# Will this change to a Trainium2 kernel pass its check?

The kernel runs 3 model parts in a row (persimmon, moonl, qwen317) on the 8 cores of one Trainium2 chip. It is written with Tile and Bass and kept as a source tree under src/, which a build step joins into one file. The check builds it, runs it in the instruction-level simulator with the race detector on, and compares the outputs with a reference. The source before the change passes.

## The change

~~~diff
--- a/src/common/tables.py
+++ b/src/common/tables.py
@@ -6,12 +6,14 @@
 OUT_OF_SIGHT = -1e30
 SEL = 80
 SWAP = 2 * P + 2 * SEL + 16
+OWN = SWAP + P
 def load(job):
-    table = np.zeros((P, 3 * P + 2 * SEL + 16), np.float32)
+    table = np.zeros((P, OWN + 48), np.float32)
     table[:, :P] = np.eye(P)
     table[:, P : 2 * P] = np.where(np.arange(P)[:, None] >= np.arange(P)[None, :], 0.0, OUT_OF_SIGHT)
     table[np.arange(P), 2 * P + SEL + np.arange(P) % 16] = 1.0
     table[np.arange(P), SWAP + (np.arange(P) ^ 32)] = 1.0
+    table[:48, OWN:], table[48, OWN:] = np.eye(48), 1.0
     source = job.nc.inline_tensor(table, name="tables")
     batch = Batch(job, job.act, "tables_landed")
     batch.load(job.mem.table32[:], source[:, :])
@@ -26,6 +28,8 @@
 def adder(job, tile, rows):
     start = 2 * P + SEL - 16 * tile
     return job.mem.table16[:, start : start + rows]
+def own(job, rows):
+    return job.mem.table16[:49, OWN : OWN + rows]
 def swap(job):
     return job.mem.table16[:, SWAP : SWAP + P]
 def vectors(job, names):
--- a/src/moonl/attention.py
+++ b/src/moonl/attention.py
@@ -1,23 +1,23 @@
 from concourse import mybir
 from src.common.attend import Attention
 from src.common.order import hold
-from src.moonl.config import HEADS, TURNED, VALUE
+from src.moonl.config import HEADS, VALUE
 class View:
     prefix, heads, chunks, chunks_a_step = "m_", HEADS, 3, 2
     dve_copies = True
     def __init__(self, job, marks):
-        self.mem, self.marks = job.mem, marks
+        self.job, self.mem, self.marks = job, job.mem, marks
         m = job.mem
-        self.operands = [m.qnT, m.knT, m.qrT, m.krT], [m.v2], [m.wo2]
+        self.operands = [m.qnT, m.knT, m.qrz, m.krT], [m.v2], [m.wo2]
         self.out_marks = (job.wo2_ready,)
     def score_marks(self, tile):
         upto = slice(0, tile + 1)
-        return [self.marks["qn"][tile], self.marks["qr"][tile], *self.marks["kn"][upto], *self.marks["kr"][upto]]
+        return [self.marks["qn"][tile], self.marks["qr"][tile], self.job.qr_cleared, *self.marks["kn"][upto], *self.marks["kr"][upto]]
     def score_terms(self, head, tile, keys):
-        m, part = self.mem, slice(TURNED * head, TURNED * head + TURNED)
+        m = self.mem
         flat = lambda t: t.rearrange("p t i -> p (t i)")
         plain = (m.qnT[:, head, tile, :], flat(m.knT[:, head])[:, keys])
-        return [plain, (m.qrT[part, tile, :], flat(m.krT[part])[:, keys])]
+        return [plain, (m.qrz[:, head, tile, :], flat(m.krT[:])[:, keys])]
     def value_marks(self, tile):
         return self.marks["v"][: tile + 1]
     def values(self, head, block):
--- a/src/moonl/plan.py
+++ b/src/moonl/plan.py
@@ -50,7 +50,7 @@
     put("own_angles", (48, 2, 2, 32), BF16, 210848, (1, 7))
     put("angles2", (128, 2, 5, 32), BF16, 211104, (1, 7))
     put("odd_flag", (128, 1), F32, 211744, (0, 8))
-    put("qrT", (128, 5, 128), BF16, 122880, (7, 8))
+    put("qrz", (128, 2, 5, 128), BF16, 122880, (7, 8))
     put("wide_angles", (128, 2, 5, 128), BF16, 176896, (5, 7))
     put("latp", (128, 3, 5, 128), BF16, 173056, (7, 7))
     put("qt", (128, 384), F32, 135424, (7, 7))
@@ -63,7 +63,7 @@
     for t in range(5):
         put(f"leaf{t}", (128, 1536), BF16, 90112 + 3072 * (t - 3) if t > 2 else 139264 + 3072 * t, (10, 11) if t > 2 else (11, 11))
     for i in range(2):
-        put(f"turn2_{i}", (128, 5, 128), F32, 124160 + 2560 * i, (7, 7))
+        put(f"turn2_{i}", (128, 5, 128), F32, 125440 + 2560 * i, (7, 7))
         put(f"silu{i}", (128, 384), F32, 162816 + 8192 * i, (9, 10))
 def load_projections(job, after):
     m, ins, load = job.mem, job.ins, job.stream.load
--- a/src/moonl/project.py
+++ b/src/moonl/project.py
@@ -1,7 +1,7 @@
 from concourse import mybir
 from src.common.order import hold
 from src.common.tables import swap
-from src.moonl.config import BLOCKS, HALVES, HEADS, LATENT_BLOCKS, PLAIN, SCALE, TILES
+from src.moonl.config import BLOCKS, HALVES, HEADS, LATENT_BLOCKS, PLAIN, SCALE, TILES, TURNED
 Op, Act = mybir.AluOpType, mybir.ActivationFunctionType
 def widen_angles(job):
     m, pool = job.mem, job.pool
@@ -22,6 +22,12 @@
         hold(act, job.P.tick(last), *after)
         src = bank.b16[:, : 128 * TILES].rearrange("p (t i) -> p t i", t=TILES)
         bank.free = job.turn2_ready = job.A.tick(act.activation(table[:], src, Act.Copy, scale=SCALE))
+    job.touch(m.qrz)
+    hold(job.pool, *after, job.G.last())
+    for h in range(HEADS):
+        other = slice(TURNED - TURNED * h, 2 * TURNED - TURNED * h)
+        job.qr_cleared = job.G.tick(job.pool.memset(m.qrz[other, h], 0.0))
+        hold(job.pool, job.qr_cleared)
 class Projection:
     def __init__(self, job):
         m = job.mem
@@ -46,7 +52,7 @@
         source = lambda k: tokens[:, :, k, :]
         by_core = lambda ap: ap.rearrange("p (r t i) -> p r t i", r=8, t=len(tiles))
         by_tile = lambda ap: ap.rearrange("p t (r i) -> p r t i", r=8)
-        job.touch(m.wq2, m.qnT, m.qrT, m.table16, m.turn2_0, m.turn2_1, m.qraw, m.qt, m.qx)
+        job.touch(m.wq2, m.qnT, m.qrz, m.table16, m.turn2_0, m.turn2_1, m.qraw, m.qt, m.qx)
         hold(pe, *job.wq2_marks)
         raw = m.qraw[:, :width]
         bank, full = self.columns(half, lambda k: m.wq2[:, k, 256:], BLOCKS, source)
@@ -69,7 +75,10 @@
         hold(dve, done)
         swapped.free = V.tick(dve.tensor_tensor(m.qx[:, :width], swapped.f32[:, :width], flat(m.turn2_1), Op.mult))
         hold(dve, swapped.free)
-        self.turned = V.tick(dve.tensor_tensor(flat(m.qrT), m.qt[:, :width], m.qx[:, :width], Op.add))
+        for h in range(HEADS):
+            rows = slice(TURNED * h, TURNED * h + TURNED)
+            dst = m.qrz[rows, h, part, :].rearrange("p t c -> p (t c)")
+            self.turned = V.tick(dve.tensor_tensor(dst, m.qt[rows, :width], m.qx[rows, :width], Op.add))
         self.note("qr", half, self.turned)
         return full
     def arrange(self, half):
--- a/src/persimmon/attention.py
+++ b/src/persimmon/attention.py
@@ -5,14 +5,12 @@
     dve_copies = False
     def __init__(self, job):
         self.job, self.mem = job, job.mem
-        self.operands = [job.mem.qkT], [job.mem.v], [job.mem.wo]
+        self.operands = [job.mem.qz, job.mem.kT], [job.mem.v], [job.mem.wo]
         self.out_marks = job.wo_marks
     def score_marks(self, tile):
-        return self.job.qkT_marks[: tile + 1]
+        return [self.job.q_cleared, *self.job.qkT_marks[: tile + 1]]
     def score_terms(self, head, tile, keys):
-        rows, pair = slice(HEAD * (head % 2), HEAD * (head % 2) + HEAD), head // 2
-        qkT = self.mem.qkT
-        return [(qkT[rows, pair, 128 * tile : 128 * tile + 128], qkT[rows, 2 + pair, keys])]
+        return [(self.mem.qz[:, head, 128 * tile : 128 * tile + 128], self.mem.kT[:, head // 2, keys])]
     def value_marks(self, tile):
         return self.job.v_marks[: tile + 1]
     def values(self, head, block):
--- a/src/persimmon/middle.py
+++ b/src/persimmon/middle.py
@@ -3,7 +3,8 @@
 from src.common.fold import fold
 from src.common.norms import layer_stats, part_stats
 from src.common.order import hold
-from src.common.tables import adder, column
+from src.common.tables import column
+from src.common.tables import own as own_selection
 from src.persimmon.config import BLOCKS, EPS
 Op = mybir.AluOpType
 PIECES = ((0, (0, 1), slice(0, 32)), (0, (2,), slice(32, 48)), (1, (0, 1, 2), slice(0, 48)))
@@ -15,14 +16,16 @@
 def sum_rows(job, group, own, banks, chunks, by_act=False):
     m = job.mem
     rows, res, received, part = tensors(job, group)
-    job.touch(res, m.x2 if by_act and group else rows, m.ones, m.bias_rows)
-    hold(job.pe, job.bias_row_marks[0], job.ones_ready)
+    job.touch(res)
     if by_act:
-        hold(job.pe, *own, job.x2_mark)
-        by_act = (adder(job, 2, 48)[:16, :], m.x2) if group else (job.ident[:32, :32], rows[:32, :])
+        job.touch(m.base0)
+        hold(job.pe, *job.base_marks)
+        bias, by_act = None, (own_selection(job, part.stop), m.base0)
     else:
+        job.touch(rows, m.ones, m.bias_rows)
+        hold(job.pe, job.bias_row_marks[0], job.ones_ready)
         hold(job.dve, *own)
-    bias = m.ones[0:1, :], m.bias_rows[0:1, :]
+        bias = m.ones[0:1, :], m.bias_rows[0:1, :]
     marks, read = fold(job, received, part.stop, chunks, banks, rows, res, bias, part.start, by_act)
     job.result([tile for _, tile in received], [read])
     return marks
--- a/src/persimmon/mlp.py
+++ b/src/persimmon/mlp.py
@@ -36,8 +36,8 @@
         return full
 def down(job, tile, out, banks, wait, chunks=range(WIDTH // 512)):
     m = job.mem
-    job.touch(m.hidT, m.wdn)
+    job.touch(m.hidT, m.wdn0, m.wdn1)
     rows = lambda k: m.hidT[:, k, tile, :]
-    weights = lambda k, cut: m.wdn[:, k, cut]
+    weights = lambda k, cut: m.wdn1[:, k - 2, cut] if k > 1 else m.wdn0[:, k, cut]
     return partial_sums(job, banks, rows, HIDDEN_BLOCKS, weights, chunks, out, wait)
 
--- a/src/persimmon/opening.py
+++ b/src/persimmon/opening.py
@@ -2,7 +2,7 @@
 from src.common.stream import Batch
 from src.persimmon import norm_in, plan
 from src.persimmon.qkv import project
-from src.persimmon.rotate import Rotation, spread_rows
+from src.persimmon.rotate import Rotation, clear, spread_rows
 from src.persimmon.rotate import tables as turn_tables
 class Opening:
     def __init__(self, job):
@@ -24,6 +24,7 @@
         job.act.preload_act_table_set("natural_log_exp_and_others")
         norms.constants(job)
         job.v_marks, job.qkT_marks = [None] * 6, [None] * 6
+        clear(job)
         self.rotation, self.sets, self.full, self.flipped = Rotation(job), {}, {}, {}
     def norm(self, half):
         job, m = self.job, self.mem
@@ -73,6 +74,6 @@
         tables.columns(self.job, self.mem.banks[6])
     def close(self):
         plan.load_bias_rows(self.job, [self.sets[5].summed, self.sets[5].ready])
-        plan.load_x2(self.job, [self.full[5]])
+        plan.load_base(self.job, [self.full[5]])
         self.job.result([self.mem.hT], [self.full[5]])
 
--- a/src/persimmon/plan.py
+++ b/src/persimmon/plan.py
@@ -20,9 +20,11 @@
         put(f"recv{i}", (128, 2048), BF16, 4096 * i, (1, 11))
     put("wqkv", (128, 3, 16, 256), BF16, 49152, (0, 0))
     put("wup", (128, 16, 1024), BF16, 73728, (0, 4))
-    put("wdn", (128, 8, 2048), BF16, 106496, (0, 6))
+    put("wdn0", (128, 2, 2048), BF16, 106496, (3, 6))
+    put("wdn1", (128, 6, 2048), BF16, 114688, (0, 6))
+    put("qz", (128, 4, 768), BF16, 106496, (0, 2))
     put("wo", (128, 2, 2048), BF16, 139264, (0, 2))
-    put("qkT", (128, 4, 768), BF16, 147456, (1, 2))
+    put("kT", (128, 2, 768), BF16, 147456, (1, 2))
     put("v", (128, 6, 256), BF16, 153600, (0, 2))
     put("hidT", (128, 8, 6, 128), BF16, 139264, (3, 6))
     for i in range(2):
@@ -42,9 +44,9 @@
     put("qkv_bias", (128, 768), BF16, 195072, (0.5, 0.5))
     put("normed0", (48, 2048), BF16, 147456, (0, 0))
     put("normed1", (48, 2048), BF16, 173056, (0, 0))
-    put("table32", (128, 560), F32, 181248, (0, 0))
-    put("vec_rows", (128, 128), BF16, 183488, (0, 0))
-    put("x2", (16, 2048), BF16, 49152, (1, 2))
+    put("table32", (128, 608), F32, 181248, (0, 0))
+    put("vec_rows", (128, 128), BF16, 186048, (0, 0))
+    put("base0", (49, 2048), BF16, 49152, (1, 2))
     put("res0", (48, 2048), F32, 156672, (1, 5))
     put("res1", (48, 2048), F32, 164864, (1, 7))
     for i in range(2):
@@ -61,8 +63,8 @@
     put("rows1", (48, 2048), BF16, 200704, (0, 11))
     for t, at in enumerate((98304, 102400, 173056, 177152, 24576, 28672)):
         put(f"page{t}", (128, 2048), BF16, at, (9, 9) if t < 2 else (10, 10))
-    put("table16", (128, 560), BF16, 204800, (0, 11))
-    put("vec_cols", (128, 128), F32, 205920, (0, 11))
+    put("table16", (128, 608), BF16, 204800, (0, 11))
+    put("vec_cols", (128, 128), F32, 212032, (0, 11))
     put("bias_rows", (33, 2048), BF16, 206432, (1, 7))
     put("ones", (33, 128), BF16, 211776, (0, 7))
     put("room", (128, 32), F32, 210528, (0, 11))
@@ -90,20 +92,27 @@
         angles.load(m.angles[:, j], ins[f"persimmon_{n}"].rearrange("(t p) c -> p t c", p=128))
 def load_weights(job, after):
     m, ins, load = job.mem, job.ins, job.stream.load
-    job.touch(m.wo, m.wup, m.wdn)
+    job.touch(m.wo, m.wup, m.wdn1)
     wo = ins["persimmon_w_o"].rearrange("(k p) c -> p k c", p=128)
     job.wo_marks = [load(m.wo[:, k, :], wo[:, k, :], after) for k in range(2)]
     wup = ins["persimmon_w_up"].rearrange("(k p) c -> p k c", p=128)
     job.wup_marks = [load(m.wup[:, 4 * k : 4 * k + 4, :], wup[:, 4 * k : 4 * k + 4, :]) for k in range(4)]
     wdn = ins["persimmon_w_down"].rearrange("(k p) c -> p k c", p=128)
-    job.wdn_marks = [load(m.wdn[:, 2 * k : 2 * k + 2, :], wdn[:, 2 * k : 2 * k + 2, :]) for k in range(4)]
+    job.wdn_marks = [load(m.wdn1[:, 2 * k - 2 : 2 * k, :], wdn[:, 2 * k : 2 * k + 2, :]) for k in range(1, 4)]
+def load_down_rest(job, after):
+    job.touch(job.mem.wdn0)
+    wdn = job.ins["persimmon_w_down"].rearrange("(k p) c -> p k c", p=128)
+    job.wdn_marks.append(job.stream.load(job.mem.wdn0[:], wdn[:, :2, :], after))
 def load_own_rows(job, half, j, batch):
     rows, first = getattr(job.mem, f"rows{half}"), job.rank if batch.engine is job.sp else job.rank_on_act
     row = first * 16 + 128 * (3 * half + j)
     batch.load(rows[16 * j : 16 * j + 16, :], job.ins["persimmon_x"][bass.ds(row, 16), :])
-def load_x2(job, after):
-    job.touch(job.mem.x2)
-    job.x2_mark = job.stream.load(job.mem.x2[:], job.ins["persimmon_x"][bass.ds(job.rank * 16 + 256, 16), :], after)
+def load_base(job, after):
+    m, ins = job.mem, job.ins
+    job.touch(m.base0)
+    sources = [ins["persimmon_x"][bass.ds(job.rank * 16 + 128 * t, 16), :] for t in range(3)]
+    sources.append(ins["persimmon_b_o"].rearrange("(o c) -> o c", o=1))
+    job.base_marks = [job.stream.load(m.base0[16 * t : 16 * t + s.shape[0], :], s, after) for t, s in enumerate(sources)]
 def load_bias_rows(job, after):
     job.touch(job.mem.bias_rows)
     job.bias_row_marks = []
--- a/src/persimmon/rotate.py
+++ b/src/persimmon/rotate.py
@@ -38,6 +38,13 @@
             hold(pool, last)
             last = G.tick(pool.tensor_scalar(m.turn_a[:, :, j, :], m.turn_a[:, :, j, :], scale, None, Op.mult))
     job.turn_ready = last
+def clear(job):
+    m = job.mem
+    job.touch(m.qz)
+    for half in range(2):
+        other = slice(64 - 64 * half, 128 - 64 * half)
+        job.q_cleared = job.G.tick(job.pool.memset(m.qz[other, half::2, :], 0.0))
+        hold(job.pool, job.q_cleared)
 class Scratch:
     def __init__(self, m, i):
         self.qk, self.turned, self.squares = (getattr(m, f"{n}{i}") for n in ("qk", "turned", "squares"))
@@ -85,13 +92,17 @@
         s.ready = job.V.tick(dve.tensor_tensor(out, s.turned[:], spread, Op.mult))
     def flip(self, t, s, bank):
         job, m, pe = self.job, self.job.mem, self.job.pe
-        job.touch(m.qkT, m.table16, bank.pair, s.qkr)
+        job.touch(m.qz, m.kT, m.table16, bank.pair, s.qkr)
         hold(pe, s.ready, bank.free)
         for j in range(4):
             last = pe.transpose(bank.b16[:, 128 * j : 128 * j + 128], s.qkr[:, 128 * j : 128 * j + 128], job.ident)
         s.flipped = job.P.tick(last)
         hold(job.act, s.flipped)
         src = bank.b16[:, :512].rearrange("p (j i) -> p j i", j=4)
-        bank.free = job.A.tick(job.act.activation(m.qkT[:, :, 128 * t : 128 * t + 128], src, Act.Copy))
+        cut = slice(128 * t, 128 * t + 128)
+        for half in range(2):
+            part = slice(64 * half, 64 * half + 64)
+            job.act.activation(m.qz[part, half::2, cut], src[part, 0:2, :], Act.Copy)
+        bank.free = job.A.tick(job.act.activation(m.kT[:, :, cut], src[:, 2:4, :], Act.Copy))
         job.qkT_marks[t] = bank.free
 
--- a/src/schedule.py
+++ b/src/schedule.py
@@ -14,6 +14,7 @@
     buffers += m.numbered("recv", range(6)) + m.numbered("page", range(6)) + m.numbered("leaf", range(5))
     buffers += m.numbered("group", range(3)) + [m.splits]
     def begun(mark):
+        persimmon_plan.load_down_rest(job, [mark])
         moonl_plan.load_projections(job, [mark])
     def raised(mark):
         moonl_plan.load_gate_up(job, [mark])
~~~

## Review

Nothing has been read yet; the diff adds, resizes or moves persimmon tiles (qz, kT, wdn0, wdn1, base0, table16, vec_cols) and moonl tiles (qrz, turn2). Which byte ranges and lifetimes does src/persimmon/plan.py give to every tile near these?

~~~text
$ cat -n src/persimmon/plan.py | sed -n '1,80p'
1	import concourse.bass as bass
2	from src.common import attend
3	from src.common.arena import BF16, F32
4	EIGHT = ("core_a", "core_b", "hbm")
5	SHARDS = {
6	    **{f"persimmon_w_{n}": (None, EIGHT) for n in ("q", "k", "v", "up")},
7	    **{f"persimmon_b_{n}": (EIGHT,) for n in ("q", "k", "v", "up")},
8	    **{f"persimmon_w_{n}": (EIGHT, None) for n in ("o", "down")},
9	}
10	VECTORS = [f"persimmon_{n}" for n in ("g_m", "b_m", "b_up")]
11	def place(mem):
12	    put = mem.place
13	    put("first0", (128, 8, 16, 48), BF16, 0, (0, 0))
14	    put("first1", (128, 8, 16, 48), BF16, 12288, (0, 0))
15	    put("gathered0", (128, 8, 16, 32), BF16, 24576, (1, 4))
16	    put("gathered1", (128, 8, 16, 16), BF16, 32768, (1, 4))
17	    put("gathered2", (128, 8, 16, 48), BF16, 36864, (1, 4))
18	    put("hT", (128, 16, 768), BF16, 24576, (0, 0))
19	    for i in range(6):
20	        put(f"recv{i}", (128, 2048), BF16, 4096 * i, (1, 11))
21	    put("wqkv", (128, 3, 16, 256), BF16, 49152, (0, 0))
22	    put("wup", (128, 16, 1024), BF16, 73728, (0, 4))
23	    put("wdn", (128, 8, 2048), BF16, 106496, (0, 6))
24	    put("wo", (128, 2, 2048), BF16, 139264, (0, 2))
25	    put("qkT", (128, 4, 768), BF16, 147456, (1, 2))
26	    put("v", (128, 6, 256), BF16, 153600, (0, 2))
27	    put("hidT", (128, 8, 6, 128), BF16, 139264, (3, 6))
28	    for i in range(2):
29	        put(f"qk{i}", (128, 8, 64), F32, 156672 + 2048 * i, (0, 0))
30	        put(f"turned{i}", (128, 8, 64), F32, 160768 + 2048 * i, (0, 0))
31	        put(f"squares{i}", (128, 8, 64), F32, 164864 + 2048 * i, (0, 0))
32	        put(f"crossed{i}", (128, 8, 32), F32, 168960 + 1024 * i, (0, 0))
33	        put(f"qkr{i}", (128, 512), BF16, 171008 + 1024 * i, (0, 0))
34	        put(f"qk_sums{i}", (128, 16), F32, 180288 + 64 * i, (0, 1))
35	    put("turn_a", (128, 6, 2, 64), F32, 206432, (0.5, 0.5))
36	    put("turn_b", (128, 6, 2, 32), F32, 193536, (0.5, 0.5))
37	    put("angles", (128, 2, 6, 16), BF16, 177792, (0, 0))
38	    put("head_gain", (128, 2, 64), F32, 183744, (0, 0))
39	    put("small_rows", (1, 896), BF16, 184256, (0, 0))
40	    put("norm_cols16", (128, 2, 16), BF16, 179968, (0, 0))
41	    put("norm_cols", (128, 2, 16), F32, 180032, (0, 0))
42	    put("qkv_bias", (128, 768), BF16, 195072, (0.5, 0.5))
43	    put("normed0", (48, 2048), BF16, 147456, (0, 0))
44	    put("normed1", (48, 2048), BF16, 173056, (0, 0))
45	    put("table32", (128, 560), F32, 181248, (0, 0))
46	    put("vec_rows", (128, 128), BF16, 183488, (0, 0))
47	    put("x2", (16, 2048), BF16, 49152, (1, 2))
48	    put("res0", (48, 2048), F32, 156672, (1, 5))
49	    put("res1", (48, 2048), F32, 164864, (1, 7))
50	    for i in range(2):
51	        put(f"relu{i}", (128, 384), F32, 151552 + 1536 * i, (3, 4))
52	    attend.place(mem, "p_", 173056, (1, 2))
53	    for i in range(3):
54	        put(f"send{i}", (128, 2048), BF16, 181248 + 4096 * i, (1, 10))
55	    put("firstT0", (128, 16, 48), BF16, 193536, (0, 0))
56	    put("firstT1", (128, 16, 48), BF16, 195072, (0, 0))
57	    put("flipped0", (128, 16, 32), BF16, 193536, (1, 4))
58	    put("flipped1", (128, 16, 16), BF16, 194560, (1, 4))
59	    put("flipped2", (128, 16, 48), BF16, 195072, (1, 4))
60	    put("rows0", (48, 2048), BF16, 196608, (0, 11))
61	    put("rows1", (48, 2048), BF16, 200704, (0, 11))
62	    for t, at in enumerate((98304, 102400, 173056, 177152, 24576, 28672)):
63	        put(f"page{t}", (128, 2048), BF16, at, (9, 9) if t < 2 else (10, 10))
64	    put("table16", (128, 560), BF16, 204800, (0, 11))
65	    put("vec_cols", (128, 128), F32, 205920, (0, 11))
66	    put("bias_rows", (33, 2048), BF16, 206432, (1, 7))
67	    put("ones", (33, 128), BF16, 211776, (0, 7))
68	    put("room", (128, 32), F32, 210528, (0, 11))
69	    put("room2", (128, 32), F32, 210656, (0, 11))
70	    put("eps", (128, 2), F32, 210784, (0, 11))
71	def load_norm_columns(job):
72	    m, ins = job.mem, job.ins
73	    job.touch(m.norm_cols16)
74	    cols = ((j, ins[f"persimmon_{n}"].rearrange("(p k) -> p k", k=16)) for j, n in enumerate(("g_a", "b_a")))
75	    job.norm_cols_marks = [job.stream.load(m.norm_cols16[:, j, :], src) for j, src in cols]
76	def load_projections(job, part):
77	    m, ks = job.mem, slice(8 * part, 8 * part + 8)
78	    job.touch(m.wqkv)
79	    for j, n in enumerate("qkv"):
80	        w = job.ins[f"persimmon_w_{n}"].rearrange("(p k) c -> p k c", k=16)
~~~

The diff leaves open how overlapping bytes are policed. What does place in the arena check, and what is the SBUF limit?

~~~text
$ cat -n src/common/arena.py | sed -n '1,80p'
1	from concourse import mybir
2	from src.common.order import Ring
3	F32, BF16 = mybir.dt.float32, mybir.dt.bfloat16
4	SIZE = {F32: 4, BF16: 2}
5	BASE = 16512
6	BYTES = 212736
7	class Bank:
8	    def __init__(self, pair, half):
9	        self.pair = pair
10	        self.f32 = pair[:, 512 * half : 512 * half + 512]
11	        self.b16 = self.f32.bitcast(BF16)
12	        self.free = None
13	class Arena:
14	    def __init__(self, nc):
15	        self.nc, self.placed, self.mem = nc, [], {}
16	        self.slab = nc.alloc_sbuf_tensor("slab", [128, BYTES], mybir.dt.uint8)
17	        self.pairs = [nc.alloc_psum_tensor(f"pair{i}", [128, 1024], F32) for i in range(4)]
18	        self.banks = [Bank(self.pairs[i // 2], i % 2) for i in range(8)]
19	    def place(self, name, shape, dtype, at, phases):
20	        size = SIZE[dtype]
21	        for n in shape[1:]:
22	            size *= n
23	        assert at % 32 == 0 and at + size <= BYTES, (name, at, size)
24	        for other, lo, hi, first, last in self.placed:
25	            apart = at >= hi or lo >= at + size or phases[0] > last or first > phases[1]
26	            assert apart, f"{name} at {at}+{size} meets {other} at {lo}..{hi}"
27	        self.placed.append((name, at, at + size, *phases))
28	        self.mem[name] = self.nc.alloc_sbuf_tensor_at(name, list(shape), dtype, offset=BASE + at)
29	        return self.mem[name]
30	    def __getattr__(self, name):
31	        return self.__dict__["mem"][name]
32	    def numbered(self, name, numbers):
33	        return [self.mem[f"{name}{i}"] for i in numbers]
34	    def ring(self, *numbers):
35	        return Ring(self.banks[i] for i in numbers)
~~~

The arena lines show place asserts 32-byte alignment, the 212736-byte end and no overlap within overlapping phases; touch is not defined there. The diff adds load_down_rest ahead of moonl load_projections in begun. When is begun called, and which phases order the queue loads?

~~~text
$ cat -n src/schedule.py | sed -n '1,80p'
1	from src import ending, handover
2	from src.moonl import plan as moonl_plan
3	from src.moonl import program as moonl_program
4	from src.persimmon import plan as persimmon_plan
5	from src.persimmon import program as persimmon_program
6	from src.qwen317 import plan as qwen317_plan
7	VECTORS = persimmon_plan.VECTORS + moonl_plan.VECTORS
8	def run(job):
9	    persimmon_plan.place(job.mem)
10	    moonl_plan.place(job.mem)
11	    qwen317_plan.place(job.mem)
12	    m = job.mem
13	    buffers = [m.gathered0, m.gathered1, m.gathered2, m.tokens0, m.tokens1, m.latent0, m.latent1, m.partials3]
14	    buffers += m.numbered("recv", range(6)) + m.numbered("page", range(6)) + m.numbered("leaf", range(5))
15	    buffers += m.numbered("group", range(3)) + [m.splits]
16	    def begun(mark):
17	        moonl_plan.load_projections(job, [mark])
18	    def raised(mark):
19	        moonl_plan.load_gate_up(job, [mark])
20	        moonl_plan.load_attention(job, [mark])
21	    with job.tc.manual_schedule():
22	        opened = persimmon_program.opening(job, VECTORS)
23	        with job.exchange.block([t[:] for t in buffers], sends=38):
24	            persimmon_program.attention_and_up(job, *opened, begun, raised)
25	            units, steps, projected = handover.down_and_entry(job)
26	            fillers = ending.fillers(job)
27	            moonl_program.attention_and_middle(job, steps, fillers)
28	            ending.run(job, projected, units.read, fillers)
~~~

The change adds stream loads (four for base0 instead of one) and moves one wdn load. How does the stream issue loads, count semaphores and order waits on its queue?

~~~text
$ cat -n src/common/stream.py | sed -n '1,80p'
1	from src.common.order import Mark, hold
2	class Stream:
3	    def __init__(self, job, depth):
4	        self.job, self.depth, self.count = job, depth, 0
5	        self.sems = [job.tc.alloc_semaphore(f"load{i}") for i in range(depth)]
6	    def load(self, dst, src, after=()):
7	        sp, lap, sem = self.job.sp, self.count // self.depth, self.sems[self.count % self.depth]
8	        if lap:
9	            sp.wait_ge(sem, 16 * lap)
10	        hold(sp, *after)
11	        sp.dma_start(dst, src).then_inc(sem, 16)
12	        self.count += 1
13	        return Mark(sem, 16 * lap + 16)
14	class Batch:
15	    def __init__(self, job, engine, name):
16	        self.engine, self.sem, self.count = engine, job.tc.alloc_semaphore(name), 0
17	    def load(self, dst, src):
18	        self.engine.dma_start(dst, src).then_inc(self.sem, 16)
19	        self.count += 1
20	    def landed(self):
21	        return Mark(self.sem, 16 * self.count)
~~~

Where are begun and raised called, with which marks, and after which reads of qz, base0 and kT?

~~~text
$ cat -n src/persimmon/program.py | sed -n '78,140p'
78	    with job.section():
79	        third = sums(1, 2, 5)
80	        measure(1, 1, second)
81	        advance(steps, 1)
82	        fourth = sums(1, 3, 4)
83	        measure(1, 2, third)
84	        rows = tile(4)
85	    x.scatter(received[4][:], rows[:])
86	    with job.section():
87	        normed = middle.norm_rows(job, 1, measure(1, 3, fourth))
88	        rows = tile(5)
89	    x.scatter(received[5][:], rows[:])
90	    assert next(steps, None) is None
91	    with job.section():
92	        own1 = middle.flip(job, 1, normed, m.banks[4:6])
93	    x.gather(m.gathered1[:], own1[:])
94	    up = mlp.Up(job)
95	    with job.section():
96	        up.blocks(0, range(0, 4))
97	        marks = middle.sum_rows(job, 2, own[1], m.ring(6, 7), range(4))
98	        normed = middle.norm_rows(job, 2, middle.measure(job, 2, marks, range(4)))
99	        up.blocks(0, range(4, 7))
100	        own2 = middle.flip(job, 2, normed, m.banks[4:6])
101	    x.gather(m.gathered2[:], own2[:])
102	    with job.section():
103	        up.blocks(0, range(7, 8))
104	        up.blocks(1, range(8))
105	    with job.section():
106	        begun(up.blocks(2, range(1)))
107	        raised(up.blocks(2, range(1, 8)))
108	    job.up_ready = up.ready
~~~

Whether the clear in Opening and the close loads are ordered is open. What does opening.py run in which order, including the mark full[5]?

~~~text
$ cat -n src/persimmon/opening.py | sed -n '1,80p'
1	from src.common import norms, tables
2	from src.common.stream import Batch
3	from src.persimmon import norm_in, plan
4	from src.persimmon.qkv import project
5	from src.persimmon.rotate import Rotation, spread_rows
6	from src.persimmon.rotate import tables as turn_tables
7	class Opening:
8	    def __init__(self, job):
9	        m = self.mem = job.mem
10	        self.job = job
11	        job.touch(m.rows0, m.rows1)
12	        batches = [Batch(job, engine, f"own_rows{half}") for half, engine in enumerate((job.sp, job.act))]
13	        for j in range(3):
14	            for half, batch in enumerate(batches):
15	                plan.load_own_rows(job, half, j, batch)
16	        self.own = [[b.landed()] for b in batches]
17	        plan.load_norm_columns(job)
18	        job.wqkv_marks = [[], []]
19	        plan.load_projections(job, 0)
20	        plan.load_projections(job, 1)
21	        tables.load(job)
22	        self.rows, self.angles = Batch(job, job.act, "rows_landed"), Batch(job, job.act, "angles_landed")
23	        plan.load_rows(job, self.rows, self.angles)
24	        job.act.preload_act_table_set("natural_log_exp_and_others")
25	        norms.constants(job)
26	        job.v_marks, job.qkT_marks = [None] * 6, [None] * 6
27	        self.rotation, self.sets, self.full, self.flipped = Rotation(job), {}, {}, {}
28	    def norm(self, half):
29	        job, m = self.job, self.mem
30	        normed = norm_in.norm_half(job, half, self.own[half])
31	        if not half:
32	            tables.cast(job)
33	            norm_in.columns(job)
34	        norm_in.flip_half(job, half, normed, m.banks[4:6] if half else m.banks[6:8])
35	    def spread(self, vectors):
36	        tables.vectors(self.job, vectors)
37	        spread_rows(self.job, self.rows.landed(), self.angles.landed(), self.mem.banks[6:8])
38	        turn_tables(self.job)
39	    def arrange(self, half):
40	        marks = norm_in.arrange(self.job, half)
41	        if half:
42	            plan.load_weights(self.job, marks[-2:])
43	        self.flipped.update(dict.fromkeys(range(3 * half, 3 * half + 3), marks))
44	    def banks(self, t):
45	        return (self.mem.banks[t], self.mem.banks[3 + t]) if t < 3 else (self.mem.banks[1], self.mem.banks[3])
46	    def all(self, t):
47	        self.full[t] = project(self.job, t, self.flipped[t], *self.banks(t))
48	    def quarter(self, t, i):
49	        self.full[t] = project(self.job, t, self.flipped[t], *self.banks(t), range(4 * i, 4 * i + 4))
50	    def begin(self, t):
51	        self.sets[t] = self.rotation.begin(t, self.full[t], *self.banks(t))
52	    def measure(self, t):
53	        self.rotation.measure(self.sets[t])
54	    def finish(self, t):
55	        self.rotation.finish(self.sets[t])
56	    def flip(self, t, bank):
57	        self.rotation.flip(t, self.sets[t], self.mem.banks[bank])
58	    def projections(self, vectors):
59	        self.arrange(0)
60	        self.all(0)
61	        self.spread(vectors)
62	        self.begin(0)
63	        self.all(1)
64	        self.arrange(1)
65	        self.measure(0)
66	        self.begin(1)
67	        self.finish(0)
68	        self.all(2)
69	        self.measure(1)
70	        self.begin(2)
71	        self.finish(1)
72	        self.flip(0, 7)
73	        tables.columns(self.job, self.mem.banks[6])
74	    def close(self):
75	        plan.load_bias_rows(self.job, [self.sets[5].summed, self.sets[5].ready])
76	        plan.load_x2(self.job, [self.full[5]])
77	        self.job.result([self.mem.hT], [self.full[5]])
~~~

SP issues the bias loads (held on sets[5]) before the base loads, and begun gets its mark after every sums() call. What is `after` at the new qrz memset, and what does `part` mean in Projection?

~~~text
$ cat -n src/moonl/project.py | sed -n '1,80p'
1	from concourse import mybir
2	from src.common.order import hold
3	from src.common.tables import swap
4	from src.moonl.config import BLOCKS, HALVES, HEADS, LATENT_BLOCKS, PLAIN, SCALE, TILES
5	Op, Act = mybir.AluOpType, mybir.ActivationFunctionType
6	def widen_angles(job):
7	    m, pool = job.mem, job.pool
8	    job.touch(m.angles2, m.wide_angles)
9	    hold(pool, *job.angle2_marks)
10	    for j in range(2):
11	        for part in range(4):
12	            dst = m.wide_angles[:, j, :, 32 * part : 32 * part + 32]
13	            sign = -1.0 if j == 1 and part % 2 == 0 else 1.0
14	            job.widened = job.G.tick(pool.tensor_scalar(dst, m.angles2[:, j], sign, None, Op.mult))
15	def turn_tables(job, bank, after):
16	    m, pe, act = job.mem, job.pe, job.act
17	    job.touch(m.turn2_0, m.turn2_1, m.wide_angles, m.table16, bank.pair)
18	    for j, table in enumerate((m.turn2_0, m.turn2_1)):
19	        hold(pe, job.widened, bank.free)
20	        for t in range(TILES):
21	            last = pe.transpose(bank.b16[:, 128 * t : 128 * t + 128], m.wide_angles[:, j, t, :], job.ident)
22	        hold(act, job.P.tick(last), *after)
23	        src = bank.b16[:, : 128 * TILES].rearrange("p (t i) -> p t i", t=TILES)
24	        bank.free = job.turn2_ready = job.A.tick(act.activation(table[:], src, Act.Copy, scale=SCALE))
25	class Projection:
26	    def __init__(self, job):
27	        m = job.mem
28	        self.job, self.banks, self.swap_banks = job, m.ring(0, 1, 2, 3), m.ring(4, 5)
29	        self.marks = {n: [None] * TILES for n in ("qn", "qr", "kn", "kr", "v")}
30	        self.turned = self.moved = None
31	    def columns(self, half, weights, blocks, source):
32	        job, pe, width = self.job, self.job.pe, 128 * len(HALVES[half])
33	        bank = self.banks.next()
34	        job.touch(bank.pair)
35	        hold(pe, bank.free)
36	        for k in range(blocks):
37	            last = pe.matmul(bank.f32[:, :width], weights(k), source(k), start=k == 0, stop=k == blocks - 1)
38	        return bank, job.P.tick(last)
39	    def note(self, name, half, mark):
40	        for t in HALVES[half]:
41	            self.marks[name][t] = mark
42	    def queries(self, half):
43	        job, m, pe, dve, act, V = self.job, self.job.mem, self.job.pe, self.job.dve, self.job.act, self.job.V
44	        tokens, tiles = getattr(m, f"tokens{half}"), HALVES[half]
45	        width, part = 128 * len(tiles), slice(tiles[0], tiles[-1] + 1)
46	        source = lambda k: tokens[:, :, k, :]
47	        by_core = lambda ap: ap.rearrange("p (r t i) -> p r t i", r=8, t=len(tiles))
48	        by_tile = lambda ap: ap.rearrange("p t (r i) -> p r t i", r=8)
49	        job.touch(m.wq2, m.qnT, m.qrT, m.table16, m.turn2_0, m.turn2_1, m.qraw, m.qt, m.qx)
50	        hold(pe, *job.wq2_marks)
51	        raw = m.qraw[:, :width]
52	        bank, full = self.columns(half, lambda k: m.wq2[:, k, 256:], BLOCKS, source)
53	        hold(act, full, self.turned)
54	        dst = by_tile(raw.rearrange("p (t c) -> p t c", t=len(tiles)))
55	        bank.free = copied = job.A.tick(act.activation(dst, by_core(bank.f32[:, :width]), Act.Copy))
56	        for h in range(HEADS):
57	            bank, full = self.columns(half, lambda k: m.wq2[:, k, PLAIN * h : PLAIN * h + PLAIN], BLOCKS, source)
58	            hold(act, full)
59	            dst = by_tile(m.qnT[:, h, part, :])
60	            bank.free = job.A.tick(act.activation(dst, by_core(bank.f32[:, :width]), Act.Copy, scale=SCALE))
61	            self.note("qn", half, bank.free)
62	        swapped = self.swap_banks.next()
63	        job.touch(swapped.pair)
64	        hold(pe, copied, swapped.free)
65	        done = job.P.tick(pe.matmul(swapped.f32[:, :width], swap(job), raw, start=True, stop=True))
66	        flat = lambda t: t[:, part, :].rearrange("p t c -> p (t c)")
67	        hold(dve, copied, job.turn2_ready)
68	        dve.tensor_tensor(m.qt[:, :width], raw, flat(m.turn2_0), Op.mult)
69	        hold(dve, done)
70	        swapped.free = V.tick(dve.tensor_tensor(m.qx[:, :width], swapped.f32[:, :width], flat(m.turn2_1), Op.mult))
71	        hold(dve, swapped.free)
72	        self.turned = V.tick(dve.tensor_tensor(flat(m.qrT), m.qt[:, :width], m.qx[:, :width], Op.add))
73	        self.note("qr", half, self.turned)
74	        return full
75	    def arrange(self, half):
76	        job, m, dve, tiles = self.job, self.job.mem, self.job.dve, HALVES[half]
77	        latent, part = getattr(m, f"latent{half}"), slice(tiles[0], tiles[-1] + 1)
78	        job.touch(m.krT, m.latp)
79	        by_tile = lambda ap: ap.rearrange("p t (r i) -> p r t i", r=8)
80	        for k in range(LATENT_BLOCKS + 1):
~~~

The mark guarding the bytes of wdn1 under qrz and turn2 is still open. What does handover.py pass as after, and where does it call down with wdn_marks?

~~~text
$ cat -n src/handover.py | sed -n '1,60p'
1	from src.common.attend import advance
2	from src.moonl import attention, enter, project
3	from src.moonl import plan as moonl_plan
4	from src.moonl.config import HALVES, ORDER, WIDTH, rows
5	from src.persimmon import mlp, tail
6	from src.qwen317 import plan as qwen317_plan
7	def norm_entry(job, half):
8	    m = job.mem
9	    job.tail_marks[half] = tail.rows_out(job, HALVES[half], m.ring(6, 7))[-1:]
10	    own = getattr(m, f"rows{half}")[:, :WIDTH]
11	    return enter.norm(job, slice(0, rows(half)), own, job.tail_marks[half], m.entry_normed)
12	def first_half(job, banks):
13	    m, x = job.mem, job.exchange
14	    for t in range(5):
15	        out = job.send_rows()
16	        with job.section():
17	            if t == 3:
18	                project.widen_angles(job)
19	                attention.silence_copy(job)
20	            if t == 4:
21	                normed = norm_entry(job, 0)
22	            copies, _ = mlp.down(job, t, out, banks, (job.up_ready, *job.wdn_marks))
23	            job.result([out], copies)
24	        x.scatter(getattr(m, f"recv{t}")[:], out[:])
25	    with job.section():
26	        own, flipped = enter.flip(job, 0, m.entry_normed, normed, "moonl_g_a", m.banks[4:6])
27	    x.gather(m.tokens0[:], own[:])
28	    return own, flipped
29	def second_half(job, banks, own, flipped):
30	    m, x, out = job.mem, job.exchange, job.send_rows()
31	    projection = project.Projection(job)
32	    with job.section():
33	        ready = enter.latent(job, 0, own, flipped, m.banks[6])
34	        first, _ = mlp.down(job, 5, out, banks, (), range(2))
35	        lat = enter.flip_latent(job, 0, ready, m.banks[7])
36	        job.touch(out)
37	    x.gather(m.latent0[:], lat[:])
38	    with job.section():
39	        normed = norm_entry(job, 1)
40	        rest, lowered = mlp.down(job, 5, out, banks, (), range(2, 4))
41	        job.result([out], [*first, *rest])
42	        own, flipped = enter.flip(job, 1, m.entry_normed, normed, "moonl_g_a", m.banks[4:6])
43	        moonl_plan.load_down(job, 0, [lowered])
44	    x.gather(m.tokens1[:], own[:])
45	    x.scatter(m.recv5[:], out[:])
46	    with job.section():
47	        project.turn_tables(job, m.banks[4], [lowered])
48	        ready = enter.latent(job, 1, own, flipped, m.banks[6])
49	        asked = projection.queries(0)
50	        job.result([m.tokens0], [asked])
51	        moonl_plan.load_down(job, 1, [asked])
52	        lat = enter.flip_latent(job, 1, ready, m.banks[7])
53	    x.gather(m.latent1[:], lat[:])
54	    return projection
55	def down_and_entry(job):
56	    m, banks = job.mem, job.mem.ring(0, 1, 2, 3)
57	    job.tail_marks, job.normed2_read, job.latn_read = [None, None], None, None
58	    job.wdn2_marks, job.kcache_marks = [None] * 2, [None] * 4
59	    projection = second_half(job, banks, *first_half(job, banks))
60	    units = attention.begin(job, projection.marks)
~~~

Those lines show after is [lowered] from down tile 5; in project.py, part in Projection is the tile slice. The begun mark comes from Up.blocks, not yet read. Which engine tick does Up.blocks return, and which other operands does down use?

~~~text
$ cat -n src/persimmon/mlp.py | sed -n '1,60p'
1	from concourse import mybir
2	from src.common.order import Ring, Slot, hold
3	from src.common.products import partial_sums
4	from src.persimmon.config import BLOCKS, GROUPS, HIDDEN_BLOCKS, WIDTH
5	Op, Act = mybir.AluOpType, mybir.ActivationFunctionType
6	class Up:
7	    def __init__(self, job):
8	        m = job.mem
9	        self.job, self.banks = job, m.ring(0, 1, 2, 3)
10	        self.relus = Ring([Slot(m.relu0), Slot(m.relu1)])
11	    def blocks(self, group, which):
12	        job, m, pe, act, dve = self.job, self.job.mem, self.job.pe, self.job.act, self.job.dve
13	        tokens, tiles = getattr(m, f"gathered{group}"), GROUPS[group]
14	        width = 128 * len(tiles)
15	        job.result([tokens], [])
16	        job.touch(m.wup, m.hidT, m.vec_cols)
17	        for h in which:
18	            bank, slot = self.banks.next(), self.relus.next()
19	            job.touch(bank.pair, slot.t)
20	            hold(pe, bank.free)
21	            for k in range(BLOCKS):
22	                if k % 4 == 0:
23	                    hold(pe, job.wup_marks[k // 4])
24	                w = m.wup[:, k, 128 * h : 128 * h + 128]
25	                last = pe.matmul(bank.f32[:, :width], w, tokens[:, :, k, :], start=k == 0, stop=k == BLOCKS - 1)
26	            full = job.P.tick(last)
27	            hold(act, full, slot.free)
28	            bias = m.vec_cols[:, job.vec_first["persimmon_b_up"] + h :][:, :1]
29	            bank.free = job.A.tick(act.activation(slot.t[:, :width], bank.f32[:, :width], Act.Relu, bias=bias))
30	            hold(dve, bank.free)
31	            out = m.hidT[:, h, tiles[0] : tiles[-1] + 1, :].rearrange("p t (r i) -> p r t i", i=16)
32	            src = slot.t[:, :width].rearrange("p (r t i) -> p r t i", r=8, t=len(tiles))
33	            slot.free = job.V.tick(dve.tensor_tensor(out, src, src, Op.mult))
34	        self.ready = slot.free
35	        job.results.append(full)
36	        return full
37	def down(job, tile, out, banks, wait, chunks=range(WIDTH // 512)):
38	    m = job.mem
39	    job.touch(m.hidT, m.wdn)
40	    rows = lambda k: m.hidT[:, k, tile, :]
41	    weights = lambda k, cut: m.wdn[:, k, cut]
42	    return partial_sums(job, banks, rows, HIDDEN_BLOCKS, weights, chunks, out, wait)
~~~

The krT product now contracts all 128 partitions. Which partitions of krT does arrange write, by which engine, and does one kr mark cover both halves?

~~~text
$ cat -n src/moonl/project.py | sed -n '75,125p'
75	    def arrange(self, half):
76	        job, m, dve, tiles = self.job, self.job.mem, self.job.dve, HALVES[half]
77	        latent, part = getattr(m, f"latent{half}"), slice(tiles[0], tiles[-1] + 1)
78	        job.touch(m.krT, m.latp)
79	        by_tile = lambda ap: ap.rearrange("p t (r i) -> p r t i", r=8)
80	        for k in range(LATENT_BLOCKS + 1):
81	            dst = m.latp[:, k, part, :] if k < LATENT_BLOCKS else m.krT[:, part, :]
82	            moved = dve.tensor_copy(by_tile(dst), latent[:, :, k, :].rearrange("p r (t i) -> p r t i", i=16))
83	        self.moved = job.V.tick(moved)
84	        self.note("kr", half, self.moved)
85	        job.result([latent], [self.moved])
86	    def keys_values(self, half):
87	        job, m, pe, dve, act, tiles = self.job, self.job.mem, self.job.pe, self.job.dve, self.job.act, HALVES[half]
88	        part, width = slice(tiles[0], tiles[-1] + 1), 128 * len(tiles)
89	        job.touch(m.wlift, m.knT, m.v2, m.latp)
90	        hold(pe, job.wlift_mark, self.moved)
91	        source = lambda k: m.latp[:, k, part, :].rearrange("p t c -> p (t c)")
92	        for h in range(HEADS):
93	            bank, full = self.columns(half, lambda k: m.wlift[:, k, 256 * h : 256 * h + PLAIN], LATENT_BLOCKS, source)
94	            hold(act, full)
95	            dst = m.knT[:, h, part, :].rearrange("p t c -> p (t c)")
96	            bank.free = job.A.tick(act.activation(dst, bank.f32[:, :width], Act.Copy))
97	            self.note("kn", half, bank.free)
98	        values = m.wlift[:].rearrange("p k (h e) -> p k h e", h=HEADS)
99	        for t in tiles:
100	            bank = self.banks.next()
101	            job.touch(bank.pair)
102	            hold(pe, bank.free)
103	            for k in range(LATENT_BLOCKS):
104	                last = pe.matmul(bank.f32[:, :256], m.latp[:, k, t, :], values[:, k, :, PLAIN:], start=k == 0, stop=k == LATENT_BLOCKS - 1)
105	            full = job.P.tick(last)
106	            hold(dve, full)
107	            bank.free = self.marks["v"][t] = job.V.tick(dve.tensor_copy(m.v2[:, t, :], bank.f32[:, :256]))
108	        return full
~~~

krT is copied over all partitions, under one kr mark for each half of the tiles. Flip now issues two unticked ACT writes before the ticked one. Which pages in docs/ speak of in-order completion on one engine, or of limits of matmul partitions?

~~~text
$ grep -rnE 'in order|in-order|program order|same engine|partition start|start partition|zero.{0,20}NaN' docs
(library or docs, not printed)
~~~

The grep pointed to 02-psum.md line 210. The scratch marks are open. What do lines 40 to 97 of rotate.py show about engines that read the scratch under res0 and about flip?

~~~text
$ cat -n src/persimmon/rotate.py | sed -n '22,97p'
22	    job.angles_landed = angles_landed
23	def tables(job):
24	    m, pool, G = job.mem, job.pool, job.G
25	    job.touch(m.turn_a, m.turn_b, m.angles, m.head_gain)
26	    hold(pool, *job.spread_marks, job.angles_landed)
27	    cos, sin = m.angles[:, 0], m.angles[:, 1]
28	    for j, scale in ((0, SCALE), (1, 1.0)):
29	        every = lambda cut: m.head_gain[:, j, cut].unsqueeze(1).broadcast_to([128, TILES, cut.stop - cut.start])
30	        rest = slice(2 * TURN, HEAD)
31	        for to, other, sign in PARTS:
32	            pool.tensor_tensor(m.turn_a[:, :, j, to], cos, every(to), Op.mult)
33	            last = G.tick(pool.tensor_tensor(m.turn_b[:, :, j, to], sin, every(other), Op.mult))
34	            hold(pool, last)
35	            last = G.tick(pool.tensor_scalar(m.turn_b[:, :, j, to], m.turn_b[:, :, j, to], sign * scale, None, Op.mult))
36	        last = G.tick(pool.tensor_copy(m.turn_a[:, :, j, rest], every(rest)))
37	        if scale != 1.0:
38	            hold(pool, last)
39	            last = G.tick(pool.tensor_scalar(m.turn_a[:, :, j, :], m.turn_a[:, :, j, :], scale, None, Op.mult))
40	    job.turn_ready = last
41	class Scratch:
42	    def __init__(self, m, i):
43	        self.qk, self.turned, self.squares = (getattr(m, f"{n}{i}") for n in ("qk", "turned", "squares"))
44	        self.crossed, self.qkr, self.sums = (getattr(m, f"{n}{i}") for n in ("crossed", "qkr", "qk_sums"))
45	        self.squared = self.reduced = self.summed = self.flipped = self.ready = None
46	class Rotation:
47	    def __init__(self, job):
48	        self.job, self.sets = job, Ring([Scratch(job.mem, i) for i in range(2)])
49	    def begin(self, t, full, qk_bank, v_bank):
50	        job, m, s = self.job, self.job.mem, self.sets.next()
51	        dve, act, pool = job.dve, job.act, job.pool
52	        job.touch(m.qkv_bias, m.v, m.turn_a, m.turn_b, qk_bank.pair, v_bank.pair)
53	        job.touch(s.qk, s.turned, s.squares, s.crossed)
54	        hold(dve, full, s.squared, s.summed, *job.spread_marks)
55	        flat = s.qk[:].rearrange("p h e -> p (h e)")
56	        qk = qk_bank.free = job.V.tick(dve.tensor_tensor(flat, qk_bank.f32, m.qkv_bias[:, :512], Op.add))
57	        hold(act, qk, s.reduced)
58	        s.squared = job.A.tick(act.activation(s.squares[:], s.qk[:], Act.Square))
59	        v_bank.free = job.V.tick(dve.tensor_tensor(m.v[:, t, :], v_bank.f32[:, :256], m.qkv_bias[:, 512:], Op.add))
60	        job.v_marks[t] = v_bank.free
61	        four = lambda ap: ap.rearrange("p (j h) e -> p j h e", j=2)
62	        spread = lambda ap: ap.unsqueeze(2).broadcast_to([128, 2, 4, ap.shape[-1]])
63	        hold(pool, qk, job.turn_ready, s.ready)
64	        turned = job.G.tick(pool.tensor_tensor(four(s.turned[:]), four(s.qk[:]), spread(m.turn_a[:, t]), Op.mult))
65	        for to, other, _ in PARTS:
66	            crossed = four(s.crossed[:, :, to])
67	            last = job.G.tick(pool.tensor_tensor(crossed, four(s.qk[:, :, other]), spread(m.turn_b[:, t, :, to]), Op.mult))
68	        hold(pool, turned, last)
69	        both = s.turned[:, :, : 2 * TURN]
70	        s.summed = job.G.tick(pool.tensor_tensor(both, both, s.crossed[:], Op.add))
71	        return s
72	    def measure(self, s):
73	        job, dve = self.job, self.job.dve
74	        sums, scale = s.sums[:, :8], s.sums[:, 8:]
75	        job.touch(s.sums, s.squares)
76	        hold(dve, s.squared)
77	        s.reduced = job.V.tick(dve.tensor_reduce(sums, s.squares[:], AX.X, Op.add))
78	        s.measured = inverse_root(job, scale, sums, 1.0 / HEAD, EPS, s.reduced)
79	    def finish(self, s):
80	        job, dve = self.job, self.job.dve
81	        job.touch(s.sums, s.qkr, s.turned)
82	        hold(dve, s.measured, s.summed, s.flipped)
83	        out = s.qkr[:].rearrange("p (h e) -> p h e", h=8)
84	        spread = s.sums[:, 8:].unsqueeze(2).broadcast_to([128, 8, HEAD])
85	        s.ready = job.V.tick(dve.tensor_tensor(out, s.turned[:], spread, Op.mult))
86	    def flip(self, t, s, bank):
87	        job, m, pe = self.job, self.job.mem, self.job.pe
88	        job.touch(m.qkT, m.table16, bank.pair, s.qkr)
89	        hold(pe, s.ready, bank.free)
90	        for j in range(4):
91	            last = pe.transpose(bank.b16[:, 128 * j : 128 * j + 128], s.qkr[:, 128 * j : 128 * j + 128], job.ident)
92	        s.flipped = job.P.tick(last)
93	        hold(job.act, s.flipped)
94	        src = bank.b16[:, :512].rearrange("p (j i) -> p j i", j=4)
95	        bank.free = job.A.tick(job.act.activation(m.qkT[:, :, 128 * t : 128 * t + 128], src, Act.Copy))
96	        job.qkT_marks[t] = bank.free
~~~

The step of half::2 stays open, with low weight. What does the check print?

## Verdict

1. The change zero-pads queries (qz, qrz), adds rows and b_o through one base0 matmul, splits wdn and moves vec_rows, vec_cols and turn2.
2. Bytes: qz is 106496..112640 in phases 0-2, inside the later wdn0 ending at 114688; qrz ends at 125440, where turn2_0 starts. table16 ends at 206016 and vec_cols at 212544, below 212736.
3. qz to wdn0: begun's PE mark (program.py 106) follows every score product on PE; down waits for all wdn_marks (handover.py 22).
4. base0 over wqkv waits for full[5]. The dropped bias wait also carried the order of the res0 writes behind the scratch reads, but SP issues base0 after the bias loads, held on summed and ready, so base_marks carry that order.
5. qrz's memset waits for lowered, the last down product; scores wait for qr_cleared. krT is copied over all partitions under one mark for each half of the tiles, so zero rows meet finite keys.
6. In flip two ACT writes carry no tick, but 02-psum.md line 210 calls the ACT queue strict FIFO; the third tick likely covers them. This weighs most, with strided indexing half::2 unread. Both likely come out harmless.

Forecast: passes.

## The check

~~~text
tile_stack_persimmon_moonl_qwen317.py: 43 modules, 2112 lines
Relative error of output 0 in the simulator: 3.856e-03
Relative error of output 1 in the simulator: 5.331e-03
Relative error of output 2 in the simulator: 5.058e-03
1 passed
~~~

## What the pass rests on

The check printed 1 passed with relative errors of at most 5.331e-03, so half::2 indexing is accepted. The wait on base_marks in sum_rows is now PE's written order against the four base0 loads. Does taking it away make the check fail, and under which name?

The hold of job.pe on job.base_marks in sum_rows guards this: the selection matmul must not read base0 before its four DMA loads land. Without it the PE read of base0 at 49152 has no order after the four loads, unless Tile supplies one. By then the loads have likely landed, so the race detector should name a data race on base0 rather than unwritten bytes.

~~~diff
--- a/src/persimmon/middle.py
+++ b/src/persimmon/middle.py
@@ -19,7 +19,6 @@
     job.touch(res)
     if by_act:
         job.touch(m.base0)
-        hold(job.pe, *job.base_marks)
         bias, by_act = None, (own_selection(job, part.stop), m.base0)
     else:
         job.touch(rows, m.ones, m.bias_rows)
~~~

The check fails with RaceCondition between a DMA write of base0 and the PE matmul of sum_rows that reads it; values may already be right at that time.

~~~text
tile_stack_persimmon_moonl_qwen317.py: 43 modules, 2111 lines
E   concourse.bass_interp.WorkerRaceCondition: Worker process crashed during simulation: 1 (exit code 1), 2 (exit code 1), 3 (exit code 1), 4 (exit code 1), 5 (exit code 1), 6 (exit code 1), 7 (exit code 1), 8 (exit code 1)
E   Worker 1 raised bass_rust.RaceCondition: Single-core race (core 0)
E   READ(timed_kernel/base0_143) without proper synchronization with prior op WRITE(timed_kernel/base0_143) that updates load7 to 32, but this READ only waited on load7 >= 16. The prior op is SDMA packets on HWDGE queue of SP (qSPDynamicHW) engines 0,1,2,3,4,5,6,7,8,9,10,11,12,13,14,15 (#22 on engine 0).
E   Prior Instruction I-1676 :  SP DMACopy wait:S[section_open]>=1 out=[dt.bfloat16@timed_kernel/base0_143_set:[[2048, 16], [1, 2048]], R64[SP_bcreg0_lo:SP_bcreg0_hi]] in=[dt.bfloat16@persimmon_x_set:R[SP_tmp_10570][[2048, 16], [1, 2048]], R64[SP_bcreg0_lo:SP_bcreg0_hi]] queue=qSPDynamicHW mode=Copy oob_is_err=True cce_op=AluOpType.bypass single_packet=False ant_dge_precooked=True  update:S[load7]+=16 layer=timed_kernel
E   Current Instruction I-1774 :  PE Matmult wait:S[section_open]>=4 out=[dt.float32@pair2_set+512:[[1024, 32], [1, 512]]] in=[dt.bfloat16@timed_kernel/base0_143_set:[[2048, 49], [1, 512]], dt.bfloat16@timed_kernel/table16_171_set+560:[[608, 49], [1, 32]]] start_tensor_calc=True stop_tensor_calc=False tile_size=(64, 32) tile_position=(0, 0)  layer=timed_kernel
E   Prior WRITE AP: PhysicalAccessPattern(ap=[[2048, 16], [1, 2048]], offset=0, dtype=dt.bfloat16, dynamic_ap_info=None, memref='timed_kernel/base0_143', memsetref='timed_kernel/base0_143_set', shape_register=None, bass_ap=None)
E   Current READ AP: PhysicalAccessPattern(ap=[[2048, 49], [1, 512]], offset=0, dtype=dt.bfloat16, dynamic_ap_info=None, memref='timed_kernel/base0_143', memsetref='timed_kernel/base0_143_set', shape_register=None, bass_ap=None)
E   Shadow view of prior WRITE:685
E   Shadow view of current READ:687
E   Prior Instruction Traceback:
E     File "test_sim_stack_persimmon_moonl_qwen317.py", line 1161, in test_tile_stack_persimmon_moonl_qwen317
E       _rtest()
E     File "test_sim_stack_persimmon_moonl_qwen317.py", line 867, in test_tile_stack_persimmon_moonl_qwen317
E       _ret = tile_stack_persimmon_moonl_qwen317_kernel(tc, ins, outs)
E     File "src/main.py:9, in tile_stack_persimmon_moonl_qwen317_kernel
E       schedule__run(common_job__Job(tc, ins, outs))
E     File "src/schedule.py:23, in schedule__run
E       opened = persimmon_program__opening(job, schedule__VECTORS)
E     File "src/persimmon/program.py:42, in persimmon_program__opening
E       first.close()
E     File "src/persimmon/opening.py:77, in close
E       persimmon_plan__load_base(self.job, [self.full[5]])
E     File "src/persimmon/plan.py:115, in persimmon_plan__load_base
E       job.base_marks = [job.stream.load(m.base0[16 * t : 16 * t + s.shape[0], :], s, after) for t, s in enumerate(sources)]
E     File "src/common/stream.py:11, in load
E       sp.dma_start(dst, src).then_inc(sem, 16)
E   Current Instruction Traceback:
E     File "test_sim_stack_persimmon_moonl_qwen317.py", line 1161, in test_tile_stack_persimmon_moonl_qwen317
E       _rtest()
E     File "test_sim_stack_persimmon_moonl_qwen317.py", line 867, in test_tile_stack_persimmon_moonl_qwen317
E       _ret = tile_stack_persimmon_moonl_qwen317_kernel(tc, ins, outs)
E     File "src/main.py:9, in tile_stack_persimmon_moonl_qwen317_kernel
E       schedule__run(common_job__Job(tc, ins, outs))
E     File "src/schedule.py:25, in schedule__run
E       persimmon_program__attention_and_up(job, *opened, begun, raised)
E     File "src/persimmon/program.py:61, in persimmon_program__attention_and_up
E       marks = sums(0, 0, 5)
E     File "src/persimmon/program.py:48, in sums
E       return persimmon_middle__sum_rows(job, group, own[0], common_order__Ring([m.banks[bank]]), range(n, n + 1), True)
E     File "src/persimmon/middle.py:28, in persimmon_middle__sum_rows
...
E     File "src/common/fold.py:15, in common_fold__fold
E       pe.matmul(bank.f32[:rows, :], by_act[0], by_act[1][:, cut], start=not bias, stop=False)
E   caused by RuntimeError: in instruction I-1774: OpDebugInfo(OpDebugInfoData { op_name: None, tensorizer_id: None, filename: Some("tile_stack_persimmon_moonl_qwen317.py"), lineno: Some(281), bass_funcname: Some("common_fold__fold"), kernel_name: Some("test_tile_stack_persimmon_moonl_qwen317:timed_kernel"), 
E   (The other workers' errors are in this exception's `raised`, and on stderr.)
1 failed
~~~

## Why

In src/persimmon/middle.py, sum_rows holds PE on job.base_marks, the marks of the four SP stream loads that fill base0, before fold's matmul reads that tile. The changed kernel passed with this hold. With it alone removed, worker 1 raised RaceCondition: the matmul had waited for load7 >= 16, while the DMA write of base0 brings load7 to 32. The runs do not isolate the new byte placements, the clears of qz and qrz, the split wdn loads or the order of the res0 writes.

In the source before the change and in the version that passed, PE held the mark or marks of the stream-loaded x2 or base0 before multiplying from that tile; the version without the hold on base_marks failed with a race.

Read before the verdict: src/persimmon/plan.py:1-80, src/common/arena.py:1-80, src/schedule.py:1-80, src/common/stream.py:1-80, src/persimmon/program.py:78-140, src/persimmon/opening.py:1-80, src/moonl/project.py:1-80, src/handover.py:1-60, src/persimmon/mlp.py:1-60, src/moonl/project.py:75-125, src/persimmon/rotate.py:22-97.
